# Will this change to a Trainium2 kernel pass its check?

The kernel runs 3 model parts in a row (beit, dsv2, gptneo) on the 8 cores of one Trainium2 chip. It is written with Tile and Bass and kept as a source tree under src/, which a build step joins into one file. The check builds it, runs it in the instruction-level simulator with the race detector on, and compares the outputs with a reference. The source before the change passes.

## The change

~~~diff
--- a/src/beit/attention.py
+++ b/src/beit/attention.py
@@ -1,32 +1,34 @@
 from concourse import mybir
+from src.beit.qkv import values
 from src.common.consts import first_column
 from src.common.order import NUMBER
 from src.common.sems import RING
 from src.common.softmax import attend
 ACT = mybir.ActivationFunctionType
-def run(nc, arena, c, t, s, at, values):
+SCORES = (0, 1, 2, 6)
+def run(nc, arena, c, t, s, at):
     bv = first_column("beit_b_v")
+    own = (slice(0, 64), slice(64, 128))
     for n in (NUMBER["beit.hank0"], NUMBER["beit.hank1"]):
         nc.tensor.wait_ge(s.ring[n % RING], 16 * (n // RING + 1))
-    def scores(n):
-        h, i = n // 4, n % 4
-        own, q = slice(h * 64, h * 64 + 64), slice(i * 128, (i + 1) * 128)
-        lo = 384 - 128 * i
-        nc.tensor.matmul(arena.bank(n % 3), c.flip[:], t.hank[:, h, lo:lo + 512], start=True, stop=False)
-        nc.tensor.matmul(arena.bank(n % 3), t.qT[own, q], t.kT[own, :], start=False, stop=True).then_inc(s.pe, 1)
-    def mix(h):
-        own = slice(h * 64, h * 64 + 64)
+    def scores(tiles):
+        for n in tiles:
+            lo = 384 - 128 * (n // 2)
+            nc.tensor.matmul(arena.bank(SCORES[n % 4]), c.flip[:], t.hank[:, n % 2, lo:lo + 512], start=True, stop=False)
+        for n in tiles:
+            q = slice(n // 2 * 128, n // 2 * 128 + 128)
+            nc.tensor.matmul(arena.bank(SCORES[n % 4]), t.qT[own[n % 2], q], t.kT[own[n % 2], :], start=False, stop=True).then_inc(s.pe, 1)
+    def mix(_):
         for r in range(4):
-            mm = nc.tensor.matmul(arena.banks[4 + h][own, :], t.v[:, r, own], t.pt[:, h, r, :], start=r == 0, stop=r == 3)
+            for h in range(2):
+                mm = nc.tensor.matmul(arena.banks[4][own[h], :], t.v[:, r, own[h]], t.pt[:, h, r, :], start=r == 0, stop=r == 3)
         mm.then_inc(s.pe, 1)
-    def leave(h):
-        own = slice(h * 64, h * 64 + 64)
-        nc.scalar.activation(t.mixT[own, :], arena.banks[4 + h][own, :], ACT.Identity,
-                             bias=c.cols_a[own, bv:bv + 1], scale=1.0).then_inc(s.act, 1)
-    nc.tensor.wait_ge(s.dve, at[2])
+    def leave(_):
+        nc.scalar.activation(t.mixT[:], arena.bank(4), ACT.Identity, bias=c.cols_a[:, bv:bv + 1], scale=1.0).then_inc(s.act, 1)
+    nc.tensor.wait_ge(s.dve, at[2] - 1)
     nc.tensor.wait_ge(s.act, at[1])
-    at, left = attend(nc, arena, c, s, at, [512] * 8, scores, t.p, t.small[:, 8:40], (3, 7),
-                      lambda n: t.pt[:, n // 4, :, n % 4 * 128:n % 4 * 128 + 128], (0, 1, 2, 4, 5, 6), {0: (5, (2, 3)), 1: (8, (6, 7))}, mix, leave, 6,
-                      lambda at: values(nc, arena, t, s, at))
+    at, left = attend(nc, arena, c, s, at, [512] * 8, SCORES, 2, scores, t.p, t.small[:, 8:40], (3, 7),
+                      lambda n: t.pt[:, n % 2, :, n // 2 * 128:n // 2 * 128 + 128], (0, 1, 2, 4, 5, 6), {0: (8, (6, 7))}, mix, leave,
+                      None, lambda n, pe, act: values(nc, arena, t, s, n, pe, act))
     return at
 
--- a/src/beit/qkv.py
+++ b/src/beit/qkv.py
@@ -28,16 +28,19 @@
     nc.scalar.wait_ge(s.dve, dve + 1)
     nc.scalar.activation(t.kT[:], arena.bank(5), ACT.Identity, bias=c.cols_a[:, bk:bk + 1], scale=1.0).then_inc(s.act, 1)
     return pe + 4, act + 1, dve + 3, pool
-def values(nc, arena, t, s, at):
-    pe, act, dve, pool = at
-    load = NUMBER["beit.wv"]
-    nc.tensor.wait_ge(s.ring[load % RING], 16 * (load // RING + 1))
-    for r in range(4):
-        for k in range(8):
-            mm = nc.tensor.matmul(arena.bank(7)[:, r * 128:(r + 1) * 128], t.hT[:, k, r * 128:(r + 1) * 128], t.wv[:, k, :],
-                                  start=k == 0, stop=k == 7)
+def values(nc, arena, t, s, r, pe, act):
+    if r == 0:
+        load = NUMBER["beit.wv"]
+        nc.tensor.wait_ge(s.ring[load % RING], 16 * (load // RING + 1))
+    if r > 3:
+        return pe, act
+    for k in range(8):
+        mm = nc.tensor.matmul(arena.bank(5)[:, r * 128:(r + 1) * 128], t.hT[:, k, r * 128:(r + 1) * 128], t.wv[:, k, :],
+                              start=k == 0, stop=k == 7)
+    if r < 3:
+        return pe, act
     mm.then_inc(s.pe, 1)
     nc.scalar.wait_ge(s.pe, pe + 1)
-    nc.scalar.copy(t.v[:, :, :], arena.bank(7).rearrange("p (r e) -> p r e", r=4)).then_inc(s.act, 1)
-    return pe + 1, act + 1, dve, pool
+    nc.scalar.copy(t.v[:, :, :], arena.bank(5).rearrange("p (r e) -> p r e", r=4)).then_inc(s.act, 1)
+    return pe + 1, act + 1
 
--- a/src/beit/stages.py
+++ b/src/beit/stages.py
@@ -38,7 +38,7 @@
         at = norm_in.run(nc, arena, c, t, s)
         done.update({(s.dve, at[2] + 1): [c.cols_a[:]], (s.dve, at[2] + 2): [c.cols_b[:]]})
         at = qkv.run(nc, arena, c, t, s, at)
-        at = mix.run(nc, arena, c, t, s, at, qkv.values)
+        at = mix.run(nc, arena, c, t, s, at)
         settle(done, s, at, [t.x, t.h, t.hT, t.stats, t.aggr, t.small, t.wq, t.wk, t.wv, t.qT, t.kT, t.v, t.p, t.pt, t.mixT, t.hank,
                              t.gb, c.eye, c.flip, c.ones, c.first, c.rows_a, c.rows_b, c.eps6, *arena.banks])
 def gains(k):
--- a/src/common/order.py
+++ b/src/common/order.py
@@ -4,9 +4,9 @@
     "dsv2.wkvr2", "dsv2.wkvr3", "dsv2.lift",
     "dsv2.wo",
     "dsv2.wg0",
-    "dsv2.wu0",
+    "dsv2.wu0", "dsv2.wg1",
     "gptneo.k0", "gptneo.k1",
-    "dsv2.wg1", "dsv2.wu1", "dsv2.sg1", "dsv2.su1", "dsv2.wd0", "dsv2.wd1", "dsv2.wd2", "dsv2.wd3",
+    "dsv2.wu1", "dsv2.sg1", "dsv2.su1", "dsv2.wd0", "dsv2.wd1", "dsv2.wd2", "dsv2.wd3",
     "gptneo.wq", "gptneo.wk", "gptneo.wv", "gptneo.v0", "gptneo.v1", "gptneo.bo", "gptneo.wo",
 )
 NUMBER = {name: n for n, name in enumerate(ORDER)}
--- a/src/common/softmax.py
+++ b/src/common/softmax.py
@@ -3,17 +3,21 @@
 ALU = mybir.AluOpType
 ACT = mybir.ActivationFunctionType
 AX = mybir.AxisListType
-def attend(nc, arena, c, s, at, widths, scores, p, m, turned, dst, on_act, after, mix, leave, idle=None, between=None):
+def attend(nc, arena, c, s, at, widths, ring, group, scores, p, m, turned, dst, on_act, after, mix, leave, idle=None, fill=None):
     pe, act, dve, pool = at
-    count = len(widths)
+    count, ahead = len(widths), len(ring) // group
     of_scores, of_exp, evac, left, due = {}, {}, {}, {}, []
-    for n in range(3):
-        scores(n)
-        pe += 1
-        of_scores[n] = pe
+    def form(g):
+        tiles = range(g * group, min((g + 1) * group, count))
+        scores(tiles)
+        for i, n in enumerate(tiles):
+            of_scores[n] = pe + i + 1
+        return len(tiles)
+    for g in range(ahead):
+        pe += form(g)
     for n in range(-1, count + 1):
         if n + 1 < count:
-            sb, pn, k = arena.bank((n + 1) % 3, widths[n + 1]), p[:, (n + 1) % 3, 0:widths[n + 1]], 4 * n + 4
+            sb, pn, k = arena.bank(ring[(n + 1) % len(ring)], widths[n + 1]), p[:, (n + 1) % 3, 0:widths[n + 1]], 4 * n + 4
             nc.vector.wait_ge(s.pe, of_scores[n + 1])
             nc.vector.tensor_reduce(m[:, k:k + 1], sb, AX.X, ALU.max, negate=True).then_inc(s.dve, 1)
             dve += 1
@@ -21,9 +25,6 @@
             nc.scalar.activation(pn, sb, ACT.Exp, bias=m[:, k:k + 1], scale=1.0, accum_out=m[:, k + 1:k + 2]).then_inc(s.act, 1)
             act += 1
             of_exp[n + 1] = act
-        if n == -1 and between:
-            pe, act, dve, pool = between((pe, act, dve, pool))
-            of_values = act
         if 0 <= n < count:
             pn, k, w = p[:, n % 3, 0:widths[n]], 4 * n, widths[n]
             nc.vector.wait_ge(s.act, of_exp[n])
@@ -34,18 +35,16 @@
             nc.tensor.wait_ge(s.dve, dve)
             if n >= 2:
                 nc.tensor.wait_ge(*evac[n - 2])
-            elif between:
-                nc.tensor.wait_ge(s.act, of_values)
             tp = arena.bank16(turned[n % 2])
             for r in range(w // 128):
                 turn = nc.tensor.transpose(tp[:, r * 128:(r + 1) * 128], pn[:, r * 128:(r + 1) * 128], c.eye[:])
             turn.then_inc(s.pe, 1)
             pe += 1
             of_turn = pe
-            if n + 3 < count:
-                scores(n + 3)
-                pe += 1
-                of_scores[n + 3] = pe
+            if (n + 1) % group == 0 and n + 1 + (ahead - 1) * group < count:
+                pe += form((n + 1) // group + ahead - 1)
+            if fill is not None:
+                pe, act = fill(n, pe, act)
             if idle is not None:
                 warm(nc, arena, c, idle, 1)
         for h, ready in due:
--- a/src/dsv2/attention.py
+++ b/src/dsv2/attention.py
@@ -8,7 +8,8 @@
         nc.vector.tensor_scalar(t.residg[:, m, :].rearrange("p (r c) -> p r c", r=6), t.resid[:, 2:8, m, :],
                                 c.cols_b[:, g + m:g + m + 1], None, ALU.mult)
 def run(nc, arena, c, t, s, at):
-    def scores(n):
+    def scores(tiles):
+        n = tiles[0]
         h, i = n // 3, n % 3
         q, out = slice(i * 128, (i + 1) * 128), arena.bank(n % 3, 128 * (i + 1))
         nc.tensor.matmul(out, t.qn[:, h, q], t.kn[:, h, 0:128 * (i + 1)], start=True, stop=False)
@@ -25,7 +26,7 @@
     nc.tensor.wait_ge(s.act, at[1])
     nc.tensor.wait_ge(s.dve, at[2])
     (pe, act, dve, pool), left = attend(
-        nc, arena, c, s, at, [128, 256, 384] * 2, scores, t.p, t.small[:, 4:28], (4, 7),
+        nc, arena, c, s, at, [128, 256, 384] * 2, (0, 1, 2), 1, scores, t.p, t.small[:, 4:28], (4, 7),
         lambda n: t.pt[:, n // 3, 0:n % 3 + 1, n % 3 * 128:n % 3 * 128 + 128], (1, 4), {0: (3, (1, 2)), 1: (6, (4, 5))}, mix, leave)
     return (pe, act, dve, pool), left[0]
 
--- a/src/dsv2/stages.py
+++ b/src/dsv2/stages.py
@@ -15,6 +15,8 @@
         scatter(cc, 2, beit.flat(t.resid), b.y0T[:].rearrange("p d (s k) c -> p (d s) (k c)", k=2))
         done = {}
         with tc.tile_critical(name="dsv2_entry", done=done):
+            nc.sync.wait_ge(s.pe, 2)
+            k.load(done, "dsv2.wu0", "dsv2.wg1")
             warm(nc, arena, c, 6, 4)
             at = latents.norm(nc, arena, c, t, s)
             at = latents.turn(nc, arena, c, t, s, at)
@@ -24,11 +26,8 @@
             settle(done, s, at, [t.wqc, t.latn, t.ktmp, t.krot, t.kcs, t.small, t.hT0, t.hT1, t.qn, t.qr, t.qtab,
                                  c.eye, c.ones, c.cols_b, c.eps6, *arena.banks])
         gather(cc, 3, beit.flat(t.lat), t.lsrc[:].rearrange("p k c -> p (k c)"))
-        beit.rows(k)
         done = {}
         with tc.tile_critical(name="dsv2_mix", done=done):
-            nc.sync.wait_ge(s.pe, 1)
-            k.load(done, "dsv2.wu0", "dsv2.wu0")
             warm(nc, arena, c, 0, 10)
             at = lift.run(nc, arena, c, t, s)
             at, first = mix.run(nc, arena, c, t, s, at)
@@ -37,6 +36,7 @@
                                  c.eye, c.ones, c.mask, c.cols_b, *arena.banks])
         for h, (dst, src) in enumerate(((t.mix0, t.mixs0), (t.mix1, t.mixs1))):
             gather(cc, 4 + h, dst[:], src[:])
+        beit.rows(k)
 def experts(k):
     nc, tc, arena, c, s, t = k.nc, k.tc, k.arena, k.c, k.s, k.d
     with tc.collective(replica_groups=EVERY, shared_outs=[x[:] for x in (t.xg0, t.xg1, t.ssall, t.x2all)], sems=4) as cc:
@@ -58,7 +58,7 @@
     done = {}
     with tc.tile_critical(name="dsv2_up", done=done):
         nc.sync.wait_ge(s.pe, 1)
-        k.load(done, "dsv2.wg1", "gptneo.wo")
+        k.load(done, "dsv2.wu1", "gptneo.wo")
         warm(nc, arena, c, 7, 3)
         at = hidden.up(nc, arena, c, t, s)
         settle(done, s, at, [t.xg0, t.xg1, t.wg, t.wu, t.ssall, t.rst, t.rstg, t.gates, t.t1, t.t2, t.sil, t.hid, c.ones, c.eye, c.ones32,
~~~

## Review

The diff moves the loads dsv2.wu0 and dsv2.wg1, moves beit.rows(k) and reorders ORDER in src/common/order.py. Which lines of src/ read NUMBER, RING or s.ring, or define load and rows?

~~~text
$ grep -rnE 'NUMBER|RING|s\.ring|def load|def rows|\.load\(|beit\.rows|tile_critical' src
src/gptneo/stages.py:8:    with k.tc.tile_critical(name=f"gptneo_keys{h}", done=done):
src/gptneo/stages.py:13:    with k.tc.tile_critical(name="gptneo_x", done=done):
src/gptneo/stages.py:19:    with k.tc.tile_critical(name="gptneo_centre", done=done):
src/gptneo/stages.py:23:    with k.tc.tile_critical(name="gptneo_own", done=done):
src/gptneo/stages.py:28:    with k.tc.tile_critical(name="gptneo_scale", done=done):
src/gptneo/stages.py:34:    with tc.tile_critical(name="gptneo_qkv", done=done):
src/gptneo/stages.py:40:    with tc.tile_critical(name="gptneo_p", done=done):
src/gptneo/stages.py:47:    with tc.tile_critical(name="gptneo_mix", done=done):
src/gptneo/stages.py:54:    with k.tc.tile_critical(name="gptneo_out", done=done):
src/gptneo/stages.py:58:def rows_out(k):
src/gptneo/attention.py:2:from src.common.order import NUMBER
src/gptneo/attention.py:3:from src.common.sems import RING
src/gptneo/attention.py:45:    for load in (NUMBER["gptneo.v0"], NUMBER["gptneo.v1"]):
src/gptneo/attention.py:46:        nc.tensor.wait_ge(s.ring[load % RING], 16 * (load // RING + 1))
src/gptneo/weights.py:1:from src.common.order import NUMBER
src/gptneo/weights.py:2:from src.common.sems import RING
src/gptneo/weights.py:5:    load = NUMBER[f"gptneo.k{h}"]
src/gptneo/weights.py:6:    nc.tensor.wait_ge(s.ring[load % RING], 16 * (load // RING + 1))
src/gptneo/out_proj.py:3:from src.common.order import NUMBER
src/gptneo/out_proj.py:4:from src.common.sems import RING
src/gptneo/out_proj.py:11:    load = NUMBER["gptneo.wo"]
src/gptneo/out_proj.py:12:    nc.tensor.wait_ge(s.ring[load % RING], 16 * (load // RING + 1))
src/gptneo/out_proj.py:18:    load = NUMBER["gptneo.bo"]
src/gptneo/out_proj.py:19:    nc.vector.wait_ge(s.ring[load % RING], 16 * (load // RING + 1))
src/gptneo/loads.py:3:def loads(t, ins):
src/gptneo/qkv.py:2:from src.common.order import NUMBER
src/gptneo/qkv.py:3:from src.common.sems import RING
src/gptneo/qkv.py:9:        load = NUMBER["gptneo." + name]
src/gptneo/qkv.py:10:        nc.tensor.wait_ge(s.ring[load % RING], 16 * (load // RING + 1))
src/schedule.py:24:    def load(self, done, first, last):
src/common/stream.py:1:from src.common.order import NUMBER, ORDER
src/common/stream.py:2:from src.common.sems import RING
src/common/stream.py:4:    for i, n in enumerate(range(NUMBER[first], NUMBER[last] + 1)):
src/common/stream.py:6:        if n >= RING:
src/common/stream.py:7:            nc.sync.wait_ge(s.ring[n % RING], 16 * (n // RING))
src/common/stream.py:8:        nc.sync.dma_start(dst, src).then_inc(s.ring[n % RING], 16)
src/common/order.py:12:NUMBER = {name: n for n, name in enumerate(ORDER)}
src/common/consts.py:48:def load_columns(nc, c, s, ins):
src/common/consts.py:54:def load_first(nc, c, s, ins):
src/common/sems.py:1:RING = 24
(122 lines in all)
~~~

Lines 4 to 8 of src/common/stream.py showed that a load takes its ring semaphore from its number in ORDER, and src/common/sems.py:1 gives RING 24. The listing was cut at 40 lines, so definitions of rows are not all shown. src/schedule.py:24 defines load: what does that file show of the stage order, the rest of load, and the semaphores?

~~~text
$ cat -n src/schedule.py | sed -n '1,80p'
1	from src.beit import stages as beit
2	from src.common import consts, stream
3	from src.common.arena import BF16, Arena, Names
4	from src.common.sems import Sems
5	from src.dsv2 import stages as dsv2
6	from src.dsv2 import loads as dsv2_loads
7	from src.dsv2 import plan as dsv2_plan
8	from src.beit import loads as beit_loads
9	from src.beit import plan as beit_plan
10	from src.gptneo import loads as gptneo_loads
11	from src.gptneo import plan as gptneo_plan
12	from src.gptneo import stages as gptneo
13	class Kernel:
14	    def __init__(self, tc, ins, outs):
15	        self.tc, self.nc, self.ins, self.outs = tc, tc.nc, ins, outs
16	        self.arena = Arena(tc.nc)
17	        self.c = Names(self.arena, consts.TABLE)
18	        self.s = Sems(tc)
19	        self.b = Names(self.arena, beit_plan.TABLE)
20	        self.d = Names(self.arena, dsv2_plan.TABLE)
21	        self.g = Names(self.arena, gptneo_plan.TABLE)
22	        self.rows0 = tc.nc.dram_tensor("y0_rows", [512, 1024], BF16)
23	        self.loads = beit_loads.loads(self.b, ins) | dsv2_loads.loads(self.d, ins) | gptneo_loads.loads(self.g, ins)
24	    def load(self, done, first, last):
25	        stream.issue(self.nc, self.s, self.loads, done, first, last)
26	def run(tc, ins, outs):
27	    k = Kernel(tc, ins, outs)
28	    beit.start(k)
29	    beit.attention(k)
30	    beit.gains(k)
31	    beit.feed_forward(k)
32	    dsv2.attention(k)
33	    dsv2.experts(k)
34	    with dsv2.sums(k) as cc:
35	        dsv2.last_tokens(k, cc)
36	        beit.output(k, cc, 7)
37	        dsv2.down(k, 0, range(3))
38	        gptneo.arrived(k)
39	        dsv2.down(k, 0, range(3, 5))
40	        gptneo.centred(k)
41	        dsv2.down(k, 0, range(5, 7))
42	        gptneo.scaled(k)
43	        dsv2.down(k, 0, range(7, 8))
44	        dsv2.spread(k, cc, 0)
45	        gptneo.projections(k)
46	        dsv2.down(k, 1, range(3))
47	        gptneo.probabilities(k)
48	        dsv2.down(k, 1, range(3, 6))
49	        gptneo.attention(k, cc)
50	        dsv2.add_up(k, 0)
51	        dsv2.down(k, 1, range(6, 8))
52	        dsv2.spread(k, cc, 1)
53	        dsv2.finish(k, cc, 0)
54	        gptneo.output(k, cc)
55	        dsv2.add_up(k, 1)
56	        dsv2.finish(k, cc, 1)
57	        gptneo.rows_out(k)
~~~

src/schedule.py:26-57 gave the stage order and lines 24-25 pass load to stream.issue; semaphores are made in Sems, which those lines do not open. The diff edits src/dsv2/stages.py: what stands there around the moved load, beit.rows and gather, and which other loads are issued when, up to dsv2_up?

~~~text
$ cat -n src/dsv2/stages.py | sed -n '1,76p'
1	from contextlib import contextmanager
2	from src.beit import stages as beit
3	from src.common.exchange import EVERY, gather, scatter
4	from src.common.sems import settle
5	from src.common.warm import warm
6	from src.dsv2 import attention as mix
7	from src.dsv2 import config, down as out_sums, experts as hidden, finish as total, latents, lift, out_proj, query, weights
8	from src.gptneo import stages as gptneo
9	def attention(k):
10	    nc, tc, arena, c, s, t, b = k.nc, k.tc, k.arena, k.c, k.s, k.d, k.b
11	    land = [t.hT0, t.hT1, t.resid, t.lat, t.mix0, t.mix1]
12	    with tc.collective(replica_groups=EVERY, shared_outs=[x[:] for x in land], sems=6) as cc:
13	        for n, (dst, src) in enumerate(((t.hT0, b.h00), (t.hT1, b.h01))):
14	            gather(cc, n, beit.flat(dst), src[:].rearrange("p k c -> p (k c)"))
15	        scatter(cc, 2, beit.flat(t.resid), b.y0T[:].rearrange("p d (s k) c -> p (d s) (k c)", k=2))
16	        done = {}
17	        with tc.tile_critical(name="dsv2_entry", done=done):
18	            warm(nc, arena, c, 6, 4)
19	            at = latents.norm(nc, arena, c, t, s)
20	            at = latents.turn(nc, arena, c, t, s, at)
21	            done[(s.dve, at[2])] = [t.lsrc[:]]
22	            query.first_half(nc, arena, t)
23	            at = query.second_half(nc, arena, t, s, at)
24	            settle(done, s, at, [t.wqc, t.latn, t.ktmp, t.krot, t.kcs, t.small, t.hT0, t.hT1, t.qn, t.qr, t.qtab,
25	                                 c.eye, c.ones, c.cols_b, c.eps6, *arena.banks])
26	        gather(cc, 3, beit.flat(t.lat), t.lsrc[:].rearrange("p k c -> p (k c)"))
27	        beit.rows(k)
28	        done = {}
29	        with tc.tile_critical(name="dsv2_mix", done=done):
30	            nc.sync.wait_ge(s.pe, 1)
31	            k.load(done, "dsv2.wu0", "dsv2.wu0")
32	            warm(nc, arena, c, 0, 10)
33	            at = lift.run(nc, arena, c, t, s)
34	            at, first = mix.run(nc, arena, c, t, s, at)
35	            done[(s.act, first)] = [t.mixs0[:]]
36	            settle(done, s, at, [t.lat, t.latv, t.lift, t.kn, t.v, t.qn, t.qr, t.p, t.pt, t.small, t.mixs1, t.resid, t.residg,
37	                                 c.eye, c.ones, c.mask, c.cols_b, *arena.banks])
38	        for h, (dst, src) in enumerate(((t.mix0, t.mixs0), (t.mix1, t.mixs1))):
39	            gather(cc, 4 + h, dst[:], src[:])
40	def experts(k):
41	    nc, tc, arena, c, s, t = k.nc, k.tc, k.arena, k.c, k.s, k.d
42	    with tc.collective(replica_groups=EVERY, shared_outs=[x[:] for x in (t.xg0, t.xg1, t.ssall, t.x2all)], sems=4) as cc:
43	        done = {}
44	        with tc.tile_critical(name="dsv2_out", done=done):
45	            nc.sync.wait_ge(s.pe, 1)
46	            k.load(done, "gptneo.k0", "gptneo.k1")
47	            warm(nc, arena, c, 3, 16)
48	            at = out_proj.run(nc, arena, c, t, s)
49	            done.update({(s.dve, 1): [t.xgs0[:]], (s.dve, 4): [t.xgs1[:]], (s.dve, 5): [t.x2T[:]]})
50	            settle(done, s, at, [t.wo, t.mix0, t.mix1, t.resid, t.residg, t.x2T, t.sq, t.ssrow, c.ones, c.eye, c.cols_b,
51	                                 *[arena.banks[i] for i in (0, 1, 2, 3)]])
52	        gather(cc, 0, t.xg0[:], t.xgs0[:])
53	        gather(cc, 1, t.xg1[:], t.xgs1[:])
54	        gather(cc, 2, t.ssall[:], t.ssrow[:], "R p c -> S (R p) c")
55	        gather(cc, 3, t.x2all[:], t.x2T[:, :, 368:384], "R p m c -> S p R m c")
56	    gptneo.keys(k, 0)
57	    gptneo.keys(k, 1)
58	    done = {}
59	    with tc.tile_critical(name="dsv2_up", done=done):
60	        nc.sync.wait_ge(s.pe, 1)
61	        k.load(done, "dsv2.wg1", "gptneo.wo")
62	        warm(nc, arena, c, 7, 3)
63	        at = hidden.up(nc, arena, c, t, s)
64	        settle(done, s, at, [t.xg0, t.xg1, t.wg, t.wu, t.ssall, t.rst, t.rstg, t.gates, t.t1, t.t2, t.sil, t.hid, c.ones, c.eye, c.ones32,
65	                             c.eps6, *[arena.banks[i] for i in (0, 1, 2, 3, 4, 7)]])
66	@contextmanager
67	def sums(k):
68	    t, g = k.d, k.g
69	    land = [t.yall0, t.yall1, t.y16all, t.y1all0, t.y1all1, g.mixall, g.oall]
70	    with k.tc.collective(replica_groups=EVERY, shared_outs=[x[:] for x in land] + [k.rows0[:, :]], sems=8) as cc:
71	        yield cc
72	def last_tokens(k, cc):
73	    nc, arena, s, t = k.nc, k.arena, k.s, k.d
74	    done = {}
75	    with k.tc.tile_critical(name="dsv2_last", done=done):
76	        out_sums.last_tokens(nc, arena, t, s)
~~~

src/dsv2/stages.py:30-31 and 60-61 showed where wu0 and wg1 are issued before the change. Hazards: (a) bytes of both loads, now written in dsv2_entry after s.pe 2, may hold live tiles; (b) sync queue order and ring counts; (c) score banks 0, 1, 2, 6 and values in bank 5; (d) softmax counts. src/schedule.py:20 names dsv2_plan.TABLE: at which offsets do t.wu, t.wg and their neighbours lie?

~~~text
$ cat -n src/dsv2/plan.py | sed -n '1,80p'
1	from src.common.arena import BF16, F32
2	TABLE = {
3	    "dsv2.wqr": ("raw", 0, [128, 16, 384], BF16),
4	    "dsv2.wkvr": ("raw", 12288, [128, 16, 576], BF16),
5	    "dsv2.wqc": ("attn", 0, [128, 8, 512], BF16),
6	    "dsv2.lift": ("attn", 17408, [128, 4, 512], BF16),
7	    "dsv2.wo": ("attn", 21504, [128, 16, 256], BF16),
8	    "dsv2.wg": ("gate", 0, [128, 16, 880], BF16),
9	    "dsv2.wu": ("up", 0, [128, 16, 880], BF16),
10	    "dsv2.wd": ("down", 0, [128, 7, 2048], BF16),
11	    "dsv2.diag": ("act", 2048, [128, 16, 128], BF16),
12	    "dsv2.qtab": ("const", 3200, [128, 384], F32),
13	    "dsv2.cs": ("const", 4736, [128, 3, 128], BF16),
14	    "dsv2.kcs": ("const", 5504, [64, 128], BF16),
15	    "dsv2.gates": ("const", 5760, [128, 2, 384], BF16),
16	    "dsv2.lsrc": ("const", 7296, [128, 5, 64], BF16),
17	    "dsv2.latn": ("const", 7936, [64, 512], BF16),
18	    "dsv2.krot": ("const", 8960, [64, 2, 64], BF16),
19	    "dsv2.ktmp": ("const", 9216, [64, 2, 64], F32),
20	    "dsv2.small": ("const", 9728, [128, 64], F32),
21	    "dsv2.hT0": ("early", 0, [128, 8, 4, 64], BF16),
22	    "dsv2.hT1": ("early", 4096, [128, 8, 4, 64], BF16),
23	    "dsv2.lat": ("early", 8192, [128, 8, 5, 64], BF16),
24	    "dsv2.mix0": ("early", 13312, [128, 8, 384], BF16),
25	    "dsv2.mix1": ("early", 19456, [128, 8, 384], BF16),
26	    "dsv2.resid": ("early", 25600, [128, 8, 2, 64], BF16),
27	    "dsv2.qn": ("early", 27648, [128, 2, 384], BF16),
28	    "dsv2.qr": ("early", 29184, [128, 2, 384], BF16),
29	    "dsv2.kn": ("early", 30720, [128, 2, 384], BF16),
30	    "dsv2.v": ("early", 32256, [128, 3, 256], BF16),
31	    "dsv2.pt": ("early", 33792, [128, 2, 3, 384], BF16),
32	    "dsv2.p": ("early", 38400, [128, 3, 384], BF16),
33	    "dsv2.latv": ("act", 2048, [128, 4, 384], BF16),
34	    "dsv2.mixs0": ("act", 5120, [128, 384], BF16),
35	    "dsv2.mixs1": ("act", 5888, [128, 384], BF16),
36	    "dsv2.x2T": ("raw", 24576, [128, 2, 384], F32),
37	    "dsv2.residg": ("act", 6656, [128, 2, 384], BF16),
38	    "dsv2.xgs0": ("act", 8192, [128, 384], BF16),
39	    "dsv2.xgs1": ("act", 8960, [128, 384], BF16),
40	    "dsv2.sq": ("act", 9728, [128, 2, 384], BF16),
41	    "dsv2.ssrow": ("act", 11264, [1, 384], F32),
42	    "dsv2.xg0": ("early", 0, [128, 8, 384], BF16),
43	    "dsv2.xg1": ("early", 6144, [128, 8, 384], BF16),
44	    "dsv2.x2all": ("early", 12288, [128, 8, 2, 16], F32),
45	    "dsv2.ssall": ("early", 40960, [8, 384], F32),
46	    "dsv2.rst": ("early", 27648, [128, 384], F32),
47	    "dsv2.rstg": ("early", 29184, [128, 2, 384], F32),
48	    "dsv2.t1": ("early", 32256, [128, 2, 384], F32),
49	    "dsv2.t2": ("early", 35328, [128, 2, 384], F32),
50	    "dsv2.sil": ("early", 38400, [128, 2, 384], BF16),
51	    "dsv2.hid": ("act", 0, [128, 7, 384], BF16),
52	    "dsv2.ysrc0": ("early", 13312, [128, 8, 512], BF16),
53	    "dsv2.ysrc1": ("early", 21504, [128, 8, 256], BF16),
54	    "dsv2.yall0": ("gate", 0, [128, 8, 512], BF16),
55	    "dsv2.yall1": ("gate", 8192, [128, 8, 256], BF16),
56	    "dsv2.y16all": ("gate", 12288, [128, 8, 256], BF16),
57	    "dsv2.y1all0": ("up", 0, [128, 2, 8, 256], BF16),
58	    "dsv2.y1all1": ("up", 8192, [128, 1, 8, 256], BF16),
59	    "dsv2.y16r": ("gate", 20992, [128, 512], BF16),
60	    "dsv2.y16s": ("gate", 22016, [128, 16, 16], BF16),
61	    "dsv2.y1T0": ("gate", 25088, [128, 2, 256], BF16),
62	    "dsv2.y1T1": ("gate", 26112, [128, 2, 128], BF16),
63	    "dsv2.y1n0": ("gate", 26624, [128, 2, 256], BF16),
64	    "dsv2.y1n1": ("gate", 27648, [128, 1, 256], BF16),
65	}
~~~

src/dsv2/plan.py:8-9 put dsv2.wg in region gate and dsv2.wu in region up, both from offset 0; region bases and the other plans are not in that file. Which lines across src/ place anything in gate, up or attn, and which give the region bases?

~~~text
$ grep -rnE '"(gate|up|attn)"|w[gu][01]|\bwu\b|\bwg\b|REGION|rows0' src
src/gptneo/plan.py:6:    "gptneo.wk": ("attn", 0, [128, 16, 256], BF16),
src/gptneo/plan.py:7:    "gptneo.wv": ("attn", 8192, [128, 16, 256], BF16),
src/gptneo/plan.py:8:    "gptneo.wo": ("attn", 16384, [128, 16, 256], BF16),
src/gptneo/plan.py:9:    "gptneo.bo": ("attn", 24576, [16, 256], BF16),
src/gptneo/plan.py:10:    "gptneo.oall": ("gate", 16384, [16, 8, 256], BF16),
src/gptneo/plan.py:11:    "gptneo.mixall": ("gate", 20480, [128, 8, 32], BF16),
src/gptneo/plan.py:12:    "gptneo.xT": ("up", 20480, [128, 16, 16], BF16),
src/gptneo/plan.py:13:    "gptneo.cen": ("up", 20992, [128, 16, 16], F32),
src/gptneo/plan.py:14:    "gptneo.sq": ("up", 22016, [128, 16, 16], F32),
src/gptneo/plan.py:15:    "gptneo.hT": ("up", 23040, [128, 16, 16], BF16),
src/gptneo/plan.py:16:    "gptneo.sums": ("up", 23552, [128, 4, 16], F32),
src/gptneo/plan.py:17:    "gptneo.qf": ("up", 23808, [128, 32], F32),
src/gptneo/plan.py:18:    "gptneo.qb": ("up", 23936, [128, 32], BF16),
src/gptneo/plan.py:19:    "gptneo.vn": ("up", 24000, [128, 32], F32),
src/gptneo/plan.py:20:    "gptneo.prod": ("up", 24128, [128, 32], F32),
src/gptneo/plan.py:21:    "gptneo.sT": ("up", 24256, [128, 32], F32),
src/gptneo/plan.py:22:    "gptneo.pT": ("up", 24384, [128, 32], BF16),
src/gptneo/plan.py:23:    "gptneo.mix": ("up", 24448, [128, 32], BF16),
src/gptneo/plan.py:24:    "gptneo.small": ("up", 24512, [32, 16], F32),
src/gptneo/plan.py:25:    "gptneo.diag": ("up", 24576, [32, 32], F32),
src/gptneo/plan.py:26:    "gptneo.p": ("up", 24704, [32, 128], BF16),
src/gptneo/plan.py:27:    "gptneo.o": ("up", 24960, [16, 256], BF16),
src/gptneo/plan.py:28:    "gptneo.xr": ("up", 25472, [128, 2, 16], BF16),
src/schedule.py:22:        self.rows0 = tc.nc.dram_tensor("y0_rows", [512, 1024], BF16)
src/common/arena.py:5:REGIONS = {
src/common/arena.py:7:    "gate": (10752, 28160),
src/common/arena.py:8:    "up": (38912, 28160),
src/common/arena.py:10:    "attn": (95744, 29696),
src/common/arena.py:15:assert all(a + n <= END - BASE for a, n in REGIONS.values())
src/common/arena.py:23:        first, room = REGIONS[region]
src/common/order.py:6:    "dsv2.wg0",
src/common/order.py:7:    "dsv2.wu0",
src/common/order.py:9:    "dsv2.wg1", "dsv2.wu1", "dsv2.sg1", "dsv2.su1", "dsv2.wd0", "dsv2.wd1", "dsv2.wd2", "dsv2.wd3",
src/beit/stages.py:89:            k.load(done, "dsv2.wg0", "dsv2.wg0")
src/beit/stages.py:101:    gather(cc, n, k.rows0[:, :], t.y0[:], "R p c -> S (R p) c")
src/beit/stages.py:102:    nc.sync.dma_start(k.outs[0][:, :], k.rows0[:, :])
src/beit/plan.py:18:    "beit.p": ("gate", 0, [128, 3, 512], BF16),
src/beit/plan.py:21:    "beit.bob": ("up", 0, [128, 512], BF16),
src/beit/plan.py:22:    "beit.xown": ("up", 1024, [128, 512], BF16),
src/beit/plan.py:23:    "beit.lsa": ("up", 2048, [128, 512], BF16),
(71 lines in all)
~~~

src/common/arena.py:7-8 and 10 gave region bases and rooms; src/beit/plan.py:18 and 21-23 put beit tiles in gate and up, and the list was cut at 40 of 71 lines, so wg1's loads did not show. What else does src/beit/plan.py place in up and gate, and are p, bob, xown, lsa the complete set?

~~~text
$ cat -n src/beit/plan.py | sed -n '1,50p'
1	from src.common.arena import BF16, F32
2	TABLE = {
3	    "beit.wq": ("early", 0, [128, 8, 128], BF16),
4	    "beit.wk": ("early", 2048, [128, 8, 128], BF16),
5	    "beit.wv": ("early", 4096, [128, 8, 128], BF16),
6	    "beit.wo": ("early", 6144, [128, 8, 1024], BF16),
7	    "beit.wup": ("early", 22528, [128, 8, 512], BF16),
8	    "beit.wdn": ("early", 30720, [128, 4, 1024], BF16),
9	    "beit.hank": ("early", 38912, [128, 2, 896], BF16),
10	    "beit.x": ("down", 0, [128, 4, 1024], BF16),
11	    "beit.h": ("down", 8192, [128, 4, 1024], BF16),
12	    "beit.hT": ("down", 16384, [128, 8, 512], BF16),
13	    "beit.qT": ("down", 24576, [128, 512], BF16),
14	    "beit.kT": ("down", 25600, [128, 512], BF16),
15	    "beit.v": ("down", 26624, [128, 4, 128], BF16),
16	    "beit.mixT": ("down", 27648, [128, 512], BF16),
17	    "beit.pt": ("down", 8192, [128, 2, 4, 512], BF16),
18	    "beit.p": ("gate", 0, [128, 3, 512], BF16),
19	    "beit.x1": ("down", 16384, [128, 512], F32),
20	    "beit.hn": ("down", 18432, [128, 512], BF16),
21	    "beit.bob": ("up", 0, [128, 512], BF16),
22	    "beit.xown": ("up", 1024, [128, 512], BF16),
23	    "beit.lsa": ("up", 2048, [128, 512], BF16),
24	    "beit.xres": ("up", 3072, [128, 512], F32),
25	    "beit.hs0": ("act", 8192, [128, 4, 64], BF16),
26	    "beit.hs1": ("act", 8704, [128, 4, 64], BF16),
27	    "beit.x1bT": ("act", 9216, [128, 8, 64], F32),
28	    "beit.hall0": ("up", 10240, [128, 8, 4, 64], BF16),
29	    "beit.hall1": ("up", 14336, [128, 8, 4, 64], BF16),
30	    "beit.yall0": ("up", 18432, [128, 8, 2, 64], BF16),
31	    "beit.yall1": ("up", 20480, [128, 8, 2, 64], BF16),
32	    "beit.yall2": ("up", 22528, [128, 8, 2, 64], BF16),
33	    "beit.yall3": ("up", 24576, [128, 8, 2, 64], BF16),
34	    "beit.mixr": ("up", 26624, [128, 8, 64], BF16),
35	    "beit.ysrc0": ("down", 8192, [128, 8, 2, 64], BF16),
36	    "beit.ysrc1": ("down", 10240, [128, 8, 2, 64], BF16),
37	    "beit.ysrc2": ("down", 12288, [128, 8, 2, 64], BF16),
38	    "beit.ysrc3": ("down", 14336, [128, 8, 2, 64], BF16),
39	    "beit.hid": ("down", 24576, [128, 4, 512], BF16),
40	    "beit.y0T": ("act", 11264, [128, 2, 8, 64], BF16),
41	    "beit.h00": ("act", 8192, [128, 4, 64], BF16),
42	    "beit.h01": ("act", 8704, [128, 4, 64], BF16),
43	    "beit.y0": ("raw", 27648, [64, 1024], BF16),
44	    "beit.sq": ("act", 6656, [128, 8, 64], BF16),
45	    "beit.y0g": ("act", 4096, [128, 2, 8, 64], BF16),
46	    "beit.rinv": ("act", 7680, [128, 64], F32),
47	    "beit.stats": ("act", 13312, [128, 4, 2, 6], F32),
48	    "beit.aggr": ("act", 13504, [128, 4, 2], F32),
49	    "beit.small": ("act", 13568, [128, 64], F32),
50	    "beit.gb": ("act", 13856, [128, 2, 8], F32),
~~~

The list in src/ put wg0's load at src/beit/stages.py:89 and uses of k.rows0 at lines 101-102; beit.rows, called at src/dsv2/stages.py:27, comes from that module. Which tiles do the stages in src/beit/stages.py read and write, in which criticals, and what does rows touch that the later position could overlap?

~~~text
$ cat -n src/beit/stages.py | sed -n '22,101p'
22	        for dst, src in (*loads.own_rows(t, k.ins, k.pid), *dsv2_loads.own_rows(d, k.ins, k.pid)):
23	            nc.gpsimd.dma_start(dst, src).then_inc(k.s.rows, 16)
24	        nc.gpsimd.nop().then_inc(k.s.pool, 1)
25	        settle(done, k.s, (0, 0, 0, 1), [t.xown, t.bob, t.lsa, d.kcs])
26	def residual(k):
27	    c, s, t, done = k.c, k.s, k.b, {}
28	    with k.tc.tile_critical(name="beit_res", done=done):
29	        at = out_proj.residual(k.nc, c, t, s)
30	        settle(done, s, at, [t.xres, t.bob, t.lsa, t.xown, t.bls, c.cols_a])
31	def attention(k):
32	    nc, tc, arena, c, s, t = k.nc, k.tc, k.arena, k.c, k.s, k.b
33	    done = {}
34	    with tc.tile_critical(name="beit_in", done=done):
35	        warm(nc, arena, c, 5, 12)
36	        consts.load_first(nc, c, s, k.ins)
37	        consts.load_columns(nc, c, s, k.ins)
38	        at = norm_in.run(nc, arena, c, t, s)
39	        done.update({(s.dve, at[2] + 1): [c.cols_a[:]], (s.dve, at[2] + 2): [c.cols_b[:]]})
40	        at = qkv.run(nc, arena, c, t, s, at)
41	        at = mix.run(nc, arena, c, t, s, at, qkv.values)
42	        settle(done, s, at, [t.x, t.h, t.hT, t.stats, t.aggr, t.small, t.wq, t.wk, t.wv, t.qT, t.kT, t.v, t.p, t.pt, t.mixT, t.hank,
43	                             t.gb, c.eye, c.flip, c.ones, c.first, c.rows_a, c.rows_b, c.eps6, *arena.banks])
44	def gains(k):
45	    done = {}
46	    with k.tc.tile_critical(name="dsv2_diag", done=done):
47	        at = weights.diagonals(k.nc, k.c, k.d, k.s)
48	        settle(done, k.s, at, [k.d.diag, k.c.eye, k.c.cols_b])
49	def feed_forward(k):
50	    nc, tc, arena, c, s, t = k.nc, k.tc, k.arena, k.c, k.s, k.b
51	    land = [t.mixr, t.hall0, t.hall1, t.yall0, t.yall1, t.yall2, t.yall3]
52	    with tc.collective(replica_groups=EVERY, shared_outs=[x[:] for x in land], sems=7) as cc:
53	        scatter(cc, 0, t.mixr[:], t.mixT[:], "R p (S c) -> S p R c")
54	        dsv2.fold_query(k)
55	        residual(k)
56	        done = {}
57	        with tc.tile_critical(name="beit_out", done=done):
58	            nc.sync.wait_ge(s.pe, 1)
59	            k.load(done, "dsv2.wkvr2", "dsv2.lift")
60	            warm(nc, arena, c, 4, 8)
61	            at = out_proj.project(nc, arena, t, s)
62	            warm(nc, arena, c, 4, 8)
63	            at = out_proj.norm(nc, arena, c, t, s, at)
64	            done[(s.act, at[1])] = [t.hs0[:]]
65	            done[(s.dve, at[2])] = [t.hs1[:]]
66	            at = out_proj.turn_residual(nc, arena, c, t, s, at)
67	            settle(done, s, at, [t.mixr, t.wo, t.lsa, t.xres, t.x1, t.stats, t.aggr, t.small, t.hn, t.x1bT, t.bls, c.eye, c.eye32, c.halves, c.ones,
68	                                 c.cols_a, c.eps6, *[arena.banks[i] for i in (0, 2, 3, 4, 5, 7)]])
69	        for p in range(2):
70	            gather(cc, 1 + p, flat((t.hall0, t.hall1)[p]), (t.hs0, t.hs1)[p][:].rearrange("p k c -> p (k c)"))
71	        dsv2.tables(k)
72	        done = {}
73	        with tc.tile_critical(name="beit_mlp", done=done):
74	            nc.sync.wait_ge(s.pe, 1)
75	            k.load(done, "dsv2.wo", "dsv2.wo")
76	            warm(nc, arena, c, 6, 12)
77	            at = mlp.up(nc, arena, c, t, s)
78	            done[(s.pe, at[0])] = [t.wup[:], t.hall0[:], t.hall1[:]]
79	            at = mlp.down(nc, arena, t, s, at)
80	            for p, y in enumerate((t.ysrc0, t.ysrc1, t.ysrc2, t.ysrc3)):
81	                done.setdefault((s.act, at[1] - 6 + 2 * p), []).append(y[:])
82	            settle(done, s, at, [t.wdn, t.hid, c.cols_a, c.ones, c.eye, *arena.banks])
83	        for p in range(4):
84	            scatter(cc, 3 + p, flat((t.yall0, t.yall1, t.yall2, t.yall3)[p]), flat((t.ysrc0, t.ysrc1, t.ysrc2, t.ysrc3)[p]))
85	        done = {}
86	        with tc.tile_critical(name="beit_end", done=done):
87	            nc.scalar.preload_act_table_set("natural_log_exp_and_others")
88	            nc.sync.wait_ge(s.pe, 2)
89	            k.load(done, "dsv2.wg0", "dsv2.wg0")
90	            at = finish.run(nc, arena, c, t, k.d, s)
91	            done.update({(s.dve, at[2] - 1): [t.h00[:]], (s.dve, at[2]): [t.h01[:]]})
92	            settle(done, s, at, [t.yall0, t.yall1, t.yall2, t.yall3, t.y0T, t.y0g, t.x1bT, t.sq, t.rinv, k.d.wkvr, k.d.small,
93	                                 c.eye, c.ones, c.cols_a, c.cols_b, c.eps6, *arena.banks])
94	def rows(k):
95	    t, s, done = k.b, k.s, {}
96	    with k.tc.tile_critical(name="beit_rows", done=done):
97	        at = finish.natural(k.nc, k.arena, k.c, t, s)
98	        settle(done, s, at, [t.y0T, t.y0, k.c.eye, k.arena.banks[3]])
99	def output(k, cc, n):
100	    nc, t = k.nc, k.b
101	    gather(cc, n, k.rows0[:, :], t.y0[:], "R p c -> S (R p) c")
~~~

src/beit/plan.py also puts xres, hall0, hall1, yall0 to yall3 and mixr in up, so four tiles were not the complete set; rows touches y0T, y0 and bank 3 (src/beit/stages.py:98). Open: (e) the weaker wait s.dve at[2] - 1. From the qkv.py hunk: which DVE work makes dve+1, dve+2 and dve+3, and which bank and reader does each have?

~~~text
$ cat -n src/beit/qkv.py | sed -n '1,46p'
1	from concourse import mybir
2	from src.beit import config
3	from src.beit.norm_in import ON_ACT
4	from src.common.consts import first_column, keep_columns, turn_columns
5	from src.common.order import NUMBER
6	from src.common.sems import RING
7	ALU = mybir.AluOpType
8	ACT = mybir.ActivationFunctionType
9	def run(nc, arena, c, t, s, at):
10	    pe, act, dve, pool = at
11	    bq, bk = first_column("beit_b_q"), first_column("beit_b_k")
12	    for n in (NUMBER["beit.wq"], NUMBER["beit.wk"]):
13	        nc.tensor.wait_ge(s.ring[n % RING], 16 * (n // RING + 1))
14	    for k in range(8):
15	        on_act = sum(j in ON_ACT for j in range(k + 1))
16	        nc.tensor.wait_ge(s.act, act - 4 + on_act)
17	        nc.tensor.wait_ge(s.dve, dve - 4 + k + 1 - on_act)
18	        for bank, w in ((4, t.wq), (5, t.wk)):
19	            mm = nc.tensor.matmul(arena.bank(bank), w[:, k, :], t.hT[:, k, :], start=k == 0, stop=k == 7)
20	            if k == 7:
21	                mm.then_inc(s.pe, 1)
22	    for n, group in enumerate("ab"):
23	        turn_columns(nc, arena, c, s, group, 7 - n)
24	        nc.vector.wait_ge(s.pe, pe + 3 + n)
25	        keep_columns(nc, arena, c, s, group, 7 - n)
26	    nc.vector.wait_ge(s.dve, dve + 1)
27	    nc.vector.tensor_scalar(t.qT[:], arena.bank(4), c.cols_a[:, bq:bq + 1], config.SCALE, ALU.add, ALU.mult).then_inc(s.dve, 1)
28	    nc.scalar.wait_ge(s.dve, dve + 1)
29	    nc.scalar.activation(t.kT[:], arena.bank(5), ACT.Identity, bias=c.cols_a[:, bk:bk + 1], scale=1.0).then_inc(s.act, 1)
30	    return pe + 4, act + 1, dve + 3, pool
31	def values(nc, arena, t, s, at):
32	    pe, act, dve, pool = at
33	    load = NUMBER["beit.wv"]
34	    nc.tensor.wait_ge(s.ring[load % RING], 16 * (load // RING + 1))
35	    for r in range(4):
36	        for k in range(8):
37	            mm = nc.tensor.matmul(arena.bank(7)[:, r * 128:(r + 1) * 128], t.hT[:, k, r * 128:(r + 1) * 128], t.wv[:, k, :],
38	                                  start=k == 0, stop=k == 7)
39	    mm.then_inc(s.pe, 1)
40	    nc.scalar.wait_ge(s.pe, pe + 1)
41	    nc.scalar.copy(t.v[:, :, :], arena.bank(7).rearrange("p (r e) -> p r e", r=4)).then_inc(s.act, 1)
42	    return pe + 1, act + 1, dve, pool
~~~

src/beit/qkv.py:22-30 shows two keep_columns calls, then the t.qT write at line 27 with an increment, and the return of dve + 3; line 28 lets ACT read kT's bank after dve + 1. Hazard (e) turns on how many increments keep_columns makes. Line 4 imports it from src/common/consts.py: what do turn_columns and keep_columns increment there, and by how much?

~~~text
$ cat -n src/common/consts.py | sed -n '44,80p'
44	    g.memset(c.eps6[:], 1e-6)
45	    g.memset(c.eps5[:], 1e-5)
46	    g.memset(c.mask[:], 0.0)
47	    g.affine_select(c.mask[:], c.mask[:], [[-1, P]], ALU.is_ge, MASKED, base=0, channel_multiplier=1)
48	def load_columns(nc, c, s, ins):
49	    for group, rows, sem in (("a", c.rows_a, s.cols_a), ("b", c.rows_b, s.cols_b)):
50	        at = 0
51	        for key, n in COLUMNS[group]:
52	            nc.scalar.dma_start(rows[at:at + n, :], ins[key][:].rearrange("(k p) -> k p", p=P)).then_inc(sem, 16)
53	            at += n
54	def load_first(nc, c, s, ins):
55	    for n, key in enumerate(("beit_g_a", "beit_b_a")):
56	        nc.scalar.dma_start(c.first[:, n, :], ins[key][:].rearrange("(p k) -> p k", k=8)).then_inc(s.first, 16)
57	def turn_columns(nc, arena, c, s, group, bank):
58	    n = sum(n for _, n in COLUMNS[group])
59	    rows, sem = (c.rows_a, s.cols_a) if group == "a" else (c.rows_b, s.cols_b)
60	    nc.tensor.wait_ge(sem, 16 * len(COLUMNS[group]))
61	    nc.tensor.transpose(arena.bank16(bank)[:, 0:n], rows[0:n, :], c.eye[0:n, 0:n]).then_inc(s.pe, 1)
62	def keep_columns(nc, arena, c, s, group, bank):
63	    n = sum(n for _, n in COLUMNS[group])
64	    cols = c.cols_a if group == "a" else c.cols_b
65	    nc.vector.tensor_copy(cols[:, 0:n], arena.bank16(bank)[:, 0:n]).then_inc(s.dve, 1)
~~~

src/common/consts.py:65 makes one increment per keep_columns, so dve + 1 and dve + 2 are the column copies and dve + 3 is the t.qT write, which the wait at[2] - 1 no longer covers. Line 61 is PE work only. Does the rest of src/common/softmax.py give PE another wait on s.dve before the first scores, and what guards mix and the banks?

~~~text
$ cat -n src/common/softmax.py | sed -n '1,80p'
1	from concourse import mybir
2	from src.common.warm import warm
3	ALU = mybir.AluOpType
4	ACT = mybir.ActivationFunctionType
5	AX = mybir.AxisListType
6	def attend(nc, arena, c, s, at, widths, scores, p, m, turned, dst, on_act, after, mix, leave, idle=None, between=None):
7	    pe, act, dve, pool = at
8	    count = len(widths)
9	    of_scores, of_exp, evac, left, due = {}, {}, {}, {}, []
10	    for n in range(3):
11	        scores(n)
12	        pe += 1
13	        of_scores[n] = pe
14	    for n in range(-1, count + 1):
15	        if n + 1 < count:
16	            sb, pn, k = arena.bank((n + 1) % 3, widths[n + 1]), p[:, (n + 1) % 3, 0:widths[n + 1]], 4 * n + 4
17	            nc.vector.wait_ge(s.pe, of_scores[n + 1])
18	            nc.vector.tensor_reduce(m[:, k:k + 1], sb, AX.X, ALU.max, negate=True).then_inc(s.dve, 1)
19	            dve += 1
20	            nc.scalar.wait_ge(s.dve, dve)
21	            nc.scalar.activation(pn, sb, ACT.Exp, bias=m[:, k:k + 1], scale=1.0, accum_out=m[:, k + 1:k + 2]).then_inc(s.act, 1)
22	            act += 1
23	            of_exp[n + 1] = act
24	        if n == -1 and between:
25	            pe, act, dve, pool = between((pe, act, dve, pool))
26	            of_values = act
27	        if 0 <= n < count:
28	            pn, k, w = p[:, n % 3, 0:widths[n]], 4 * n, widths[n]
29	            nc.vector.wait_ge(s.act, of_exp[n])
30	            nc.vector.reciprocal(m[:, k + 2:k + 3], m[:, k + 1:k + 2]).then_inc(s.dve, 1)
31	            nc.vector.wait_ge(s.dve, dve + 1)
32	            nc.vector.tensor_scalar(pn, pn, m[:, k + 2:k + 3], None, ALU.mult).then_inc(s.dve, 1)
33	            dve += 2
34	            nc.tensor.wait_ge(s.dve, dve)
35	            if n >= 2:
36	                nc.tensor.wait_ge(*evac[n - 2])
37	            elif between:
38	                nc.tensor.wait_ge(s.act, of_values)
39	            tp = arena.bank16(turned[n % 2])
40	            for r in range(w // 128):
41	                turn = nc.tensor.transpose(tp[:, r * 128:(r + 1) * 128], pn[:, r * 128:(r + 1) * 128], c.eye[:])
42	            turn.then_inc(s.pe, 1)
43	            pe += 1
44	            of_turn = pe
45	            if n + 3 < count:
46	                scores(n + 3)
47	                pe += 1
48	                of_scores[n + 3] = pe
49	            if idle is not None:
50	                warm(nc, arena, c, idle, 1)
51	        for h, ready in due:
52	            nc.scalar.wait_ge(s.pe, ready)
53	            leave(h)
54	            act += 1
55	            left[h] = act
56	        due = []
57	        if n >= 1:
58	            w = widths[n - 1]
59	            src = arena.bank16(turned[(n - 1) % 2])[:, 0:w].rearrange("p (r t) -> p r t", t=128)
60	            if n - 1 in on_act:
61	                nc.scalar.wait_ge(s.pe, before_turn)
62	                nc.scalar.copy(dst(n - 1), src).then_inc(s.act, 1)
63	                act += 1
64	                evac[n - 1] = (s.act, act)
65	            else:
66	                nc.vector.wait_ge(s.pe, before_turn)
67	                nc.vector.tensor_copy(dst(n - 1), src).then_inc(s.dve, 1)
68	                dve += 1
69	                evac[n - 1] = (s.dve, dve)
70	        if n >= 0:
71	            before_turn = of_turn
72	        for h, (last, tiles) in after.items():
73	            if n == last:
74	                for i in tiles:
75	                    nc.tensor.wait_ge(*evac[i])
76	                mix(h)
77	                pe += 1
78	                due.append((h, pe))
79	    for h, ready in due:
80	        nc.scalar.wait_ge(s.pe, ready)
~~~

src/common/softmax.py gives PE no wait before the first scores, and its reduce waits for them, so hazard (e) stays unclosed; p slots and turned banks stay ordered by the evac lines. Hazard (b) is open: src/common/stream.py holds issue, named at src/schedule.py:25. Which waits, increments and done entries does issue give the moved loads?

~~~text
$ cat -n src/common/stream.py | sed -n '1,20p'
1	from src.common.order import NUMBER, ORDER
2	from src.common.sems import RING
3	def issue(nc, s, loads, done, first, last, at=0):
4	    for i, n in enumerate(range(NUMBER[first], NUMBER[last] + 1)):
5	        dst, src, tensor = loads[ORDER[n]]
6	        if n >= RING:
7	            nc.sync.wait_ge(s.ring[n % RING], 16 * (n // RING))
8	        nc.sync.dma_start(dst, src).then_inc(s.ring[n % RING], 16)
9	        nc.sync.nop().then_inc(s.sp, 1)
10	        done[(s.sp, at + i + 1)] = [tensor[:]]
~~~

src/common/stream.py:5-10 takes the loads in ORDER sequence, waits for the ring slot's earlier load, and marks the tensor done by an s.sp count after a nop. Still open is the new wait of s.pe 2 in dsv2_entry. src/dsv2/stages.py:19-20 calls latents.norm and latents.turn: how many s.pe increments do they make, and can the second one depend on the sync queue?

~~~text
$ cat -n src/dsv2/latents.py | sed -n '1,60p'
1	from concourse import mybir
2	from src.common.consts import first_column
3	from src.common.order import NUMBER
4	from src.common.sems import RING
5	ALU = mybir.AluOpType
6	ACT = mybir.ActivationFunctionType
7	def project(nc, arena, b, t, s, p):
8	    for part in (p // 2 * 2, p // 2 * 2 + 1) if p % 2 == 0 else ():
9	        load = NUMBER[f"dsv2.wkvr{part}"]
10	        nc.tensor.wait_ge(s.ring[load % RING], 16 * (load // RING + 1))
11	    nc.tensor.wait_ge(s.dve, 3 * p + 3)
12	    last = []
13	    for out, cols in ((arena.bank(0, rows=64), slice(0, 512)), (arena.bank(3, 64, rows=64), slice(512, 576))):
14	        for k in (2 * p, 2 * p + 1):
15	            for half in range(2):
16	                mm = nc.tensor.matmul(out, b.y0g[:, half, k, :], t.wkvr[:, 8 * half + k, cols],
17	                                      start=k == 0 and half == 0, stop=k == 7 and half == 1)
18	        last.append(mm)
19	    return last
20	def norm(nc, arena, c, t, s):
21	    lat, rot = arena.bank(0, rows=64), arena.bank(3, 64, rows=64)
22	    root, total, k512, scale = (t.small[0:64, i:i + 1] for i in range(4))
23	    nc.scalar.activation(k512, root, ACT.Square, scale=512.0 ** -0.5).then_inc(s.act, 1)
24	    nc.scalar.activation(t.latn[:], lat, ACT.Square, accum_out=total).then_inc(s.act, 1)
25	    nc.scalar.wait_ge(s.act, 2)
26	    nc.scalar.activation(total, total, ACT.Ln, bias=c.eps6[0:64, :], scale=k512).then_inc(s.act, 1)
27	    nc.scalar.wait_ge(s.act, 3)
28	    nc.scalar.activation(total, total, ACT.Exp, scale=-0.5).then_inc(s.act, 1)
29	    nc.vector.scalar_tensor_tensor(t.ktmp[:, 0, :], rot, root, t.kcs[:, 0:64], ALU.mult, ALU.mult)
30	    nc.vector.scalar_tensor_tensor(t.ktmp[:, 1, 0:32], rot[:, 32:64], root, t.kcs[:, 64:96], ALU.mult, ALU.mult)
31	    nc.vector.scalar_tensor_tensor(t.ktmp[:, 1, 32:64], rot[:, 0:32], root, t.kcs[:, 96:128], ALU.mult, ALU.mult).then_inc(s.dve, 1)
32	    nc.vector.wait_ge(s.dve, 1)
33	    for d in range(2):
34	        add = nc.vector.tensor_tensor(t.krot[:, d, :], t.ktmp[:, 0, :], t.ktmp[:, 1, :], ALU.add)
35	    add.then_inc(s.dve, 1)
36	    nc.vector.wait_ge(s.act, 4)
37	    nc.vector.tensor_tensor(scale, root, total, ALU.mult).then_inc(s.dve, 1)
38	    nc.vector.wait_ge(s.dve, 3)
39	    nc.vector.tensor_scalar(t.latn[:], lat, scale, None, ALU.mult).then_inc(s.dve, 1)
40	    return 0, 4, 4, 0
41	def turn(nc, arena, c, t, s, at):
42	    pe, act, dve, pool = at
43	    g = first_column("dsv2_g_c")
44	    tp = arena.bank16(5)
45	    nc.tensor.wait_ge(s.dve, dve)
46	    for k in range(4):
47	        nc.tensor.transpose(tp[:, k * 64:(k + 1) * 64], t.latn[:, k * 128:(k + 1) * 128], c.eye[0:64, 0:64])
48	    nc.tensor.transpose(tp[:, 256:320], t.krot[:, :, :].rearrange("p d c -> p (d c)"), c.eye[0:64, 0:64]).then_inc(s.pe, 1)
49	    nc.vector.wait_ge(s.pe, pe + 1)
50	    nc.vector.tensor_tensor(t.lsrc[:, 0:4, :], tp[:, 0:256].rearrange("p (k t) -> p k t", k=4),
51	                            c.cols_b[:, g:g + 4].unsqueeze(2).broadcast_to([128, 4, 64]), ALU.mult)
52	    nc.vector.tensor_copy(t.lsrc[:, 4, :], tp[:, 256:320]).then_inc(s.dve, 1)
53	    return pe + 1, act, dve + 1, pool
~~~

src/dsv2/latents.py:48 makes one s.pe increment in norm and turn together; PE waits there for DVE at line 45. The second increment, and whether it depends on the sync queue, those lines did not show; src/dsv2/query.py was not opened and likely holds it, so that deadlock risk stays open. The unguarded t.qT read weighs more. Does the check stop on that read?

## Verdict

1. The change weakens PE's wait in src/beit/attention.py from s.dve at[2] to at[2] - 1, regroups scores, merges mix in bank 4, and moves two loads and beit.rows.
2. src/beit/qkv.py:22-30: keep_columns gives dve + 1 and dve + 2 (src/common/consts.py:65); line 27 writes t.qT at dve + 3, the returned at[2]. Formerly PE waited for it.
3. Now PE waits for dve + 2. The other wait, s.act at[1], is kT's write, which followed dve + 1 (qkv.py:28-29). The first scores in attend have no wait ahead (softmax.py:9-13 and the hunk), so the first t.qT matmul is unordered with DVE's write. This likely fires.
4. Banks: 6 held group b, read by dve + 2; 5 was read by ACT before at[1]; both closed. Bank 4's mix comes after PE's later DVE waits (softmax.py:34).
5. Slots of p: tile n's evac precedes exp n + 3 (softmax.py:57-69), closed.
6. Loads: beit's up and gate tiles stand in the done lists of src/beit/stages.py before dsv2_entry, and ring numbers follow ORDER (stream.py:4-10). Rows: y0T at act 11264 meets ssrow only in dsv2_out, after the moved rows.
7. Open: s.pe 2 in dsv2_entry; turn gives one increment (latents.py:48), the second likely comes from query. Step 3 weighs most: data race on t.qT.

Forecast: data race.

## The check

~~~text
tile_stack_beit_dsv2_gptneo.py: 44 modules, 1667 lines
E   concourse.bass_interp.WorkerRaceCondition: Worker process crashed during simulation: 1 (exit code 1), 2 (exit code 1), 3 (exit code 1), 4 (exit code 1), 5 (exit code 1), 6 (exit code 1), 7 (exit code 1), 8 (exit code 1)
E   Worker 1 raised bass_rust.RaceCondition: Single-core race (core 0)
E   READ(timed_kernel/beit.qT_118) without proper synchronization with prior op WRITE(timed_kernel/beit.qT_118) which is DVE instruction #24, but this READ is only synchronized with DVE instructions through #23.
E   Prior Instruction I-527 : DVE TensorScalarPtr wait:S[dve]>=18 out=[dt.bfloat16@timed_kernel/beit.qT_118_set:[[512, 128], [1, 512]]] in=[dt.float32@bank4_set:[[512, 128], [1, 512]], dt.float32@timed_kernel/const.cols_a_103_set:[[64, 128], [1, 1]], 0.125] op0=AluOpType.add reverse0=False op1=AluOpType.mult reverse1=False apply_transpose=False is_tensor_scalar_addr=False is_scalar_tensor_tensor=False is_tensor_tensor_scan=False negate_second_output=False  update:S[dve]++1 layer=timed_kernel
E   Current Instruction I-536 :  PE Matmult out=[dt.float32@bank0_set:[[512, 128], [1, 512]]] in=[dt.bfloat16@timed_kernel/beit.kT_119_set:[[512, 64], [1, 512]], dt.bfloat16@timed_kernel/beit.qT_118_set:[[512, 64], [1, 128]]] start_tensor_calc=False stop_tensor_calc=True tile_size=(64, 128) tile_position=(0, 0)  update:S[pe]++1 layer=timed_kernel
E   Prior WRITE AP: PhysicalAccessPattern(ap=[[512, 128], [1, 512]], offset=0, dtype=dt.bfloat16, dynamic_ap_info=None, memref='timed_kernel/beit.qT_118', memsetref='timed_kernel/beit.qT_118_set', shape_register=None, bass_ap=None)
E   Current READ AP: PhysicalAccessPattern(ap=[[512, 64], [1, 128]], offset=0, dtype=dt.bfloat16, dynamic_ap_info=None, memref='timed_kernel/beit.qT_118', memsetref='timed_kernel/beit.qT_118_set', shape_register=None, bass_ap=None)
E   Shadow view of prior WRITE:230
E   Shadow view of current READ:246
E   Prior Instruction Traceback:
E     File "test_sim_stack_beit_dsv2_gptneo.py", line 1161, in test_tile_stack_beit_dsv2_gptneo
E       _rtest()
E     File "test_sim_stack_beit_dsv2_gptneo.py", line 867, in test_tile_stack_beit_dsv2_gptneo
E       _ret = tile_stack_beit_dsv2_gptneo_kernel(tc, ins, outs)
E     File "src/main.py:6, in tile_stack_beit_dsv2_gptneo_kernel
E       schedule__run(tc, ins, outs)
E     File "src/schedule.py:29, in schedule__run
E       beit_stages__attention(k)
E     File "src/beit/stages.py:40, in beit_stages__attention
E       at = beit_qkv__run(nc, arena, c, t, s, at)
E     File "src/beit/qkv.py:27, in beit_qkv__run
E       nc.vector.tensor_scalar(t.qT[:], arena.bank(4), c.cols_a[:, bq:bq + 1], beit_config__SCALE, beit_qkv__ALU.add, beit_qkv__ALU.mult).then_inc(s.dve, 1)
E   Current Instruction Traceback:
E     File "test_sim_stack_beit_dsv2_gptneo.py", line 1161, in test_tile_stack_beit_dsv2_gptneo
E       _rtest()
E     File "test_sim_stack_beit_dsv2_gptneo.py", line 867, in test_tile_stack_beit_dsv2_gptneo
E       _ret = tile_stack_beit_dsv2_gptneo_kernel(tc, ins, outs)
E     File "src/main.py:6, in tile_stack_beit_dsv2_gptneo_kernel
E       schedule__run(tc, ins, outs)
E     File "src/schedule.py:29, in schedule__run
E       beit_stages__attention(k)
E     File "src/beit/stages.py:41, in beit_stages__attention
E       at = beit_attention__run(nc, arena, c, t, s, at)
E     File "src/beit/attention.py:30, in beit_attention__run
E       at, left = common_softmax__attend(nc, arena, c, s, at, [512] * 8, beit_attention__SCORES, 2, scores, t.p, t.small[:, 8:40], (3, 7),
E     File "src/common/softmax.py:17, in common_softmax__attend
E       pe += form(g)
E     File "src/common/softmax.py:12, in form
E       scores(tiles)
E     File "src/beit/attention.py:20, in scores
E       nc.tensor.matmul(arena.bank(beit_attention__SCORES[n % 4]), t.qT[own[n % 2], q], t.kT[own[n % 2], :], start=False, stop=True).then_inc(s.pe, 1)
E   caused by RuntimeError: in instruction I-536: OpDebugInfo(OpDebugInfoData { op_name: None, tensorizer_id: None, filename: Some("tile_stack_beit_dsv2_gptneo.py"), lineno: Some(356), bass_funcname: Some("beit_attention__run.<locals>.scores"), kernel_name: Some("test_tile_stack_beit_dsv2_gptneo:timed_kernel"), 
E   (The other workers' errors are in this exception's `raised`, and on stderr.)
1 failed
~~~

## Finding the cause

The check stopped on the read of beit.qT by the PE Matmult at src/beit/attention.py:20, synchronised with DVE only through #23 while the write is #24: a data race, as weighed. Still open from the review is the wait of s.pe 2 in dsv2_entry. Which lines of src/dsv2/query.py increment s.pe, and what does PE wait for before them?

~~~text
$ grep -rnE 'def |wait_ge|then_inc|return' src/dsv2/query.py
5:def first_half(nc, arena, t):
9:def second_half(nc, arena, t, s, at):
15:        mm.then_inc(s.pe, 1)
17:            nc.vector.wait_ge(s.pe, pe + n + 1)
18:            nc.vector.tensor_tensor(t.qr[:, n // 2, :], out, t.qtab[:], ALU.mult).then_inc(s.dve, 1)
20:            nc.scalar.wait_ge(s.pe, pe + n + 1)
21:            nc.scalar.mul(t.qn[:, n // 2, :], out, config.SCALE).then_inc(s.act, 1)
22:    return pe + 4, act + 2, dve + 2, pool
~~~

src/dsv2/query.py:15 increments s.pe and line 22 returns pe + 4, and no wait on the sync queue is listed there, so s.pe 2 in dsv2_entry is reachable. The remaining fault is the t.qT read. Does a wait for dve + 3, placed between the first hank matmuls and the first t.qT matmul, let the check pass?

The race detector names the PE Matmult I-536 (src/beit/attention.py:20), which reads beit.qT while PE is synchronised with DVE only through instruction #23; the write is DVE #24, the tensor_scalar at src/beit/qkv.py:27. The two keep_columns calls make dve + 1 and dve + 2, and line 27 makes dve + 3, which run returns as at[2]. The change put at[2] - 1 in the wait before attend, so that the hank matmuls could start while t.qT is still being made. The t.qT matmul follows them on PE with no further wait: s.act at[1] covers the t.kT write at line 29, which waited only for dve + 1. The weaker wait suits the hank matmuls, but the t.qT matmuls need at[2].

~~~diff
--- a/src/beit/attention.py
+++ b/src/beit/attention.py
@@ -15,6 +15,8 @@
         for n in tiles:
             lo = 384 - 128 * (n // 2)
             nc.tensor.matmul(arena.bank(SCORES[n % 4]), c.flip[:], t.hank[:, n % 2, lo:lo + 512], start=True, stop=False)
+        if tiles[0] == 0:
+            nc.tensor.wait_ge(s.dve, at[2])
         for n in tiles:
             q = slice(n // 2 * 128, n // 2 * 128 + 128)
             nc.tensor.matmul(arena.bank(SCORES[n % 4]), t.qT[own[n % 2], q], t.kT[own[n % 2], :], start=False, stop=True).then_inc(s.pe, 1)
~~~

The race on beit.qT should be gone: PE waits for the DVE write before the first t.qT matmul, and the first hank matmuls still start early. The wait cannot block, since that write needs no scores. The check likely passes; the moved loads and rows are the remaining risk.

~~~text
tile_stack_beit_dsv2_gptneo.py: 44 modules, 1669 lines
Relative error of output 0 in the simulator: 3.509e-03
Relative error of output 1 in the simulator: 5.953e-03
Relative error of output 2 in the simulator: 6.323e-03
1 passed
~~~

## Why

In src/beit/qkv.py the two keep_columns calls raise s.dve to dve + 1 and dve + 2; line 27, which writes t.qT, makes dve + 3, returned as at[2]. In src/beit/attention.py the change made PE wait for s.dve at[2] - 1 before attend. The wait for s.act at[1] covers the t.kT write, which followed dve + 1, so neither wait ordered the first t.qT matmul after the t.qT write. The check raised RaceCondition: PE's read of beit.qT was synchronised with DVE through #23, the write being #24. With only a PE wait for at[2] added ahead of the first t.qT matmul, the run passed.

Here the check passed with PE waiting for s.dve at[2] ahead of its first t.qT matmul, and reported a race when PE waited there for s.dve at[2] - 1 and s.act at[1].

Read before the verdict: src/schedule.py:1-80, src/dsv2/stages.py:1-76, src/dsv2/plan.py:1-80, src/beit/plan.py:1-50, src/beit/stages.py:22-101, src/beit/qkv.py:1-46, src/common/consts.py:44-80, src/common/softmax.py:1-80, src/common/stream.py:1-20, src/dsv2/latents.py:1-60.
